# Will this change to a Trainium2 kernel pass its check?

The kernel runs 3 model parts in a row (granite350, mixerl, yuan) on the 8 cores of one Trainium2 chip. It is written with Tile and Bass and kept as a source tree under src/, which a build step joins into one file. The check builds it, runs it in the instruction-level simulator with the race detector on, and compares the outputs with a reference. The source before the change passes.

## The change

~~~diff
--- a/src/granite350/mlp.py
+++ b/src/granite350/mlp.py
@@ -103,7 +103,7 @@
 def output(S, nc, k, e):
     m, own = k.g, rows(e, True)
     k.y0_ready = []
-    for n, (line, eng) in enumerate(((S.dve, nc.vector), (S.pool, nc.gpsimd))):
+    for n, (line, eng) in enumerate((((S.dve, nc.vector), (S.pool, nc.gpsimd))[e], (S.pool, nc.gpsimd))):
         half = slice(512 * n, 512 * n + 512)
         k.y0_ready.append((line, line.settle(eng.tensor_tensor(m.y0[own, half], m.got[own, half], m.x1[own, half], op=ALU.add))))
         S.leave(line, m.y0, m.got, m.x1)
--- a/src/mixerl/channels.py
+++ b/src/mixerl/channels.py
@@ -51,12 +51,12 @@
 def first(S, nc, k):
     m, c, ar = k.m, k.consts, k.arena
     k.hT_ready = {}
-    scaled = yuan_fold.scale(S, nc, k, range(4, 8))
     for j in C.FIRST:
         came, power = factor(S, nc, k, j)
         S.pe.wait(S.dve, came)
         warm.keep(S, nc, k, 5, 10)
         turn(S, nc, k, j, norm(S, nc, k, j, power))
+    scaled = yuan_fold.scale(S, nc, k, range(4, 8))
     normed = norm(S, nc, k, 2, factor(S, nc, k, 2)[1])
     S.dve.wait(S.act, scaled)
     yuan_fold.add(S, nc, k, range(4, 8))
--- a/src/mixerl/order.py
+++ b/src/mixerl/order.py
@@ -16,14 +16,13 @@
         mlp.late_up(S, nc, k)
         S.pool.mark(nc.gpsimd.tensor_copy(k.consts.ident32[:], k.consts.ident[:]))
         S.leave(S.pool, k.consts.ident, k.consts.ident32)
-    k.stream.batch("y_in011", sent=(m.hn, g.y0))
+    k.stream.batch("y_in010", sent=(m.hn, g.y0))
     with section("mixer_tokens") as S:
         tokens.run(S, nc, k)
     for out, src in zip(m.x2full, m.x2b):
         ex.gather_rows(out, src)
     with section("granite_late_down") as S:
         mlp.late_down(S, nc, k)
-    ex.pair((g.got[mlp.rows(mlp.LATE, True), :], g.part[mlp.rows(mlp.LATE, False), :]))
     warm.waiting(k, 5, 20)
     k.stream.batch("y_in111", sent=m.x2b)
     with section("mixer_channels") as S:
@@ -32,11 +31,11 @@
         ex.scatter(m.got[j], m.part[j])
     with section("mixer_last") as S:
         channels.last(S, nc, k)
-        mlp.output(S, nc, k, mlp.LATE)
         yuan_fold.add(S, nc, k, (2, 3))
     with section("mixer_output") as S:
         output.first(S, nc, k)
     ex.send(m.y1[0][:], m.y1o[0][:], repeat="R p t f -> S p t R f")
+    ex.pair((g.got[mlp.rows(mlp.LATE, True), :], g.part[mlp.rows(mlp.LATE, False), :]))
     k.stream.batch("y_down1", sent=m.y1o[0:1])
     with section("yuan_fold") as S:
         yuan_fold.run(S, nc, k, range(8, 11))
--- a/src/setup.py
+++ b/src/setup.py
@@ -34,9 +34,8 @@
     granite_plan.loads_down(k.stream, k.w)
     yuan_plan.loads_in(k.stream, yw, ((0, 0, 0), (0, 0, 1)))
     mixer_plan.loads(k.stream, mw, "m_tok")
-    yuan_plan.loads_in(k.stream, yw, ((0, 1, 0),))
     mixer_plan.loads(k.stream, mw, "m_down")
-    yuan_plan.loads_in(k.stream, yw, ((0, 1, 1), *((1, g, h) for g in range(2) for h in range(2))))
+    yuan_plan.loads_in(k.stream, yw, ((0, 1, 0), (0, 1, 1), *((1, g, h) for g in range(2) for h in range(2))))
     yuan_plan.loads_down(k.stream, yw)
     k.beats = Beats(tc)
     k.sems = {n: tc.alloc_semaphore(f"in_{n}") for n in ("x", "cos", "sin", "gains", "late", "last", "rows", *k.rows)}
--- a/src/yuan/order.py
+++ b/src/yuan/order.py
@@ -1,3 +1,4 @@
+from src.granite350 import mlp
 from src.mixerl import channels
 from src.mixerl import output as mixer_output
 from src.yuan import config as C
@@ -9,6 +10,8 @@
         hidden.run(S, nc, k)
         for h in range(2):
             hidden.down(S, nc, k, 0, h, first=True)
+    with section("granite_late_output") as S:
+        mlp.output(S, nc, k, mlp.LATE)
     ex.gather(y.y0[:], k.g.y0[:])
     part(k, 0)
     part(k, 1)
--- a/src/yuan/plan.py
+++ b/src/yuan/plan.py
@@ -12,7 +12,7 @@
         rt=at("qr", "rt", [128, 2, 128], F32),
         rb=at("qr", "rb", [128, 256], F32, 1024),
         junk=[at("xs", "junk0", [128, 1024]), at("xo", "junk1", [128, 1024])],
-        hid=at("rope_a", "hid", [128, 6, 256]),
+        hid=at("p", "hid", [128, 6, 256]),
         tg=[at("mixT", f"tg{i}", [128, 256], F32, 1024 * i) for i in range(2)],
         tu=[at("mixN", f"tu{i}", [128, 256], F32, 1024 * i) for i in range(2)],
         sg=[at("x", f"sg{i}", [128, 256], F32, 1024 * i) for i in range(2)],
~~~

## Review

The diff moves the tile hid in src/yuan/plan.py from the slot "rope_a" to the slot "p". Which tiles in src/ are placed in the slots "p" and "rope_a", and where are the slots themselves sized?

~~~text
$ grep -rnE '"p"|"rope_a"|def at\b|at = |\bp=|rope_a=' src
src/common/arena.py:6:    x=2048, y0=2048, hT=2048, rope_a=4096, rope_b=4096, kr=512, v=512, qr=2048, vx=4160, kT=8192, qT=4096, p=4096,
src/common/consts.py:17:        self.gain_parts.append((self.gains[i // 2][:, 8 * (i % 2) : 8 * (i % 2) + 8], src.rearrange(order, p=128, k=8 if "h" not in order else 4)))
src/common/consts.py:28:            yield self.raw[a:b, :], src.rearrange("(k p) -> k p", p=128)
src/granite350/probs.py:5:    at = 0
src/granite350/plan.py:6:    def at(cell, name, shape, dtype=BF, at=0):
src/granite350/plan.py:12:        rope_a=at("rope_a", "rope_a", [128, 1024], F32),
src/granite350/plan.py:21:        p=[at("p", f"p{i}", [128, 512], at=1024 * i) for i in range(4)],
src/granite350/plan.py:27:        x1=at("rope_a", "x1", [128, 1024], F32),
src/granite350/plan.py:36:        sg=[at("p", f"sg{i}", [128, 512], F32, 2048 * i) for i in range(2)],
src/granite350/keys.py:8:    flat = lambda tile, kv: tile[0:64, kv].rearrange("p b t -> p (b t)")
src/build.py:85:        at = f"{path_of(self.name)}:{getattr(n, 'lineno', 0)}"
src/mixerl/plan.py:5:    def at(cell, name, shape, dtype=BF, at=0, wide=False):
src/mixerl/plan.py:30:        (w["w_tu0"].rearrange("(k p) n -> p k n", p=128), lambda t: t[:, 0:1536].rearrange("p (k n) -> p k n", k=3)),
src/mixerl/plan.py:31:        (w["w_td0"].rearrange("(k p) n -> p k n", p=128), lambda t: t[:, 1536:3072].rearrange("p (k n) -> p k n", k=4)),
src/mixerl/plan.py:35:        "m_up": ([128, 8, 512], [(w["w_c0up"].rearrange("(p k) n -> p k n", p=128), lambda t: t[:])]),
src/mixerl/plan.py:36:        "m_down": ([128, 4, 1024], [(w["w_c0down"].rearrange("(k p) n -> p k n", p=128), lambda t: t[:])]),
src/yuan/plan.py:6:    def at(cell, name, shape, dtype=BF, at=0):
src/yuan/plan.py:15:        hid=at("rope_a", "hid", [128, 6, 256]),
~~~

The last result showed p sized 4096, granite p0 to p3 and sg in "p", x1 and rope_a in "rope_a", and hid there before the change. From the src/granite350/plan.py lines 21, 27 and 36: what dtype, offset and slot do x1, got, part, y0 and sg have there, and how is at defined?

~~~text
$ cat -n src/granite350/plan.py | sed -n '1,60p'
1	from types import SimpleNamespace
2	from src.common.arena import RECV
3	from src.common.types import BF, F32
4	ORDER = "(h p k) -> p h k"
5	def tensors(ar):
6	    def at(cell, name, shape, dtype=BF, at=0):
7	        return ar.cell(cell, "g_" + name, shape, dtype, at)
8	    return SimpleNamespace(
9	        x=at("x", "x", [128, 1024]),
10	        y0=at("y0", "y0", [128, 1024]),
11	        hT=at("hT", "hT", [128, 8, 128]),
12	        rope_a=at("rope_a", "rope_a", [128, 1024], F32),
13	        rope_b=at("rope_b", "rope_b", [128, 1024], F32),
14	        kr=at("kr", "kr", [128, 256]),
15	        v=at("v", "v", [128, 256]),
16	        qr=at("qr", "qr", [128, 1024]),
17	        vx=at("vx", "vx", [128, 8, 4, 65]),
18	        kT=at("kT", "kT", [128, 4, 8, 128]),
19	        kTp=ar.place("g_kTp", [128, 4, 6, 128], BF, RECV + 36928),
20	        qT=at("qT", "qT", [128, 4, 8, 4, 16]),
21	        p=[at("p", f"p{i}", [128, 512], at=1024 * i) for i in range(4)],
22	        mixT=at("mixT", "mixT", [128, 2, 4, 128]),
23	        mixN=at("mixN", "mixN", [128, 2, 4, 2, 64]),
24	        small=at("small", "small", [128, 64], F32),
25	        mrow=at("small", "mrow", [128, 16], at=256),
26	        junk0=at("mixT", "junk0", [128, 1024]),
27	        x1=at("rope_a", "x1", [128, 1024], F32),
28	        hidT=at("rope_b", "hidT", [128, 4, 4, 128]),
29	        x1b=at("qr", "x1b", [128, 1024]),
30	        xs=[at(cell, f"xs{e}", [128, 8, 64]) for e, cell in enumerate(("xo", "part"))],
31	        xr=[ar.place(f"g_xr{e}", [128, 8, 64], BF, RECV + 28736 + 1024 * e) for e in range(2)],
32	        xT=[at("hT", "xT0", [128, 8, 128]), at("qT", "xT1", [128, 8, 128], at=2048)],
33	        got=ar.place("g_got", [128, 1024], BF, RECV),
34	        fr=ar.place("g_fr", [128, 1], F32, RECV + 30784),
35	        fo=at("small2", "fo", [128, 1], F32, 448),
36	        sg=[at("p", f"sg{i}", [128, 512], F32, 2048 * i) for i in range(2)],
37	        hid=[at("mixN", f"hid{i}", [128, 512], at=1024 * i) for i in range(2)],
38	        junk=at("qT", "junk", [128, 1024]),
39	        part=at("xs", "part", [128, 1024]),
40	        kall=ar.place("g_kall", [128, 8, 256], BF, RECV),
41	        vall=ar.place("g_vall", [128, 8, 256], BF, RECV + 4096),
42	    )
43	def tile(x, t):
44	    return x.rearrange("p (h c k) -> p h k c", h=2, k=4)[:, t // 4, t % 4, :]
45	def loads(stream, w):
46	    def rows(name, h, cols=slice(0, 1024)):
47	        return w[name].rearrange("(h p k) n -> p h k n", h=2, k=4)[:, h, :, cols]
48	    def narrow(name):
49	        part = (w[name].rearrange("(h p k) n -> p h (k n)", h=2, k=4), lambda t: t[:].rearrange("p (h k) n -> p h (k n)", h=2))
50	        stream.add(name, [128, 8, 256], [part])
51	    def queries(n):
52	        parts = [(rows("w_q", h, slice(512 * n, 512 * n + 512)), lambda t, h=h: t[:, 4 * h : 4 * h + 4, :]) for h in range(2)]
53	        stream.add(f"w_q{n}", [128, 8, 512], parts)
54	    narrow("w_k")
55	    queries(0)
56	    narrow("w_v")
57	    queries(1)
58	    wo = w["w_o"].rearrange("(kp kv g e) n -> kp kv e g n", kp=2, kv=2, g=4)
59	    for kp in range(2):
60	        stream.add(f"w_o{kp}", [128, 4, 1024], [(wo[kp, kv], lambda t, kv=kv: t[64 * kv : 64 * kv + 64]) for kv in range(2)])
~~~

Those lines put x1 over rope_a whole, sg over p whole, part in slot xs, y0 in slot y0 and got at RECV offset 0. The diff's context places junk0 in xs. Which yuan tiles stand in p, rope_a, xs, y0 or at RECV in src/yuan/plan.py?

~~~text
$ cat -n src/yuan/plan.py | sed -n '1,60p'
1	from types import SimpleNamespace
2	from src.common.arena import RECV
3	from src.common.types import BF, F32
4	from src.yuan import config as C
5	def tensors(ar):
6	    def at(cell, name, shape, dtype=BF, at=0):
7	        return ar.cell(cell, "y_" + name, shape, dtype, at)
8	    def recv(at, name, shape):
9	        return ar.place("y_" + name, shape, BF, RECV + at)
10	    return SimpleNamespace(
11	        yT=at("rope_b", "yT", [128, 8, 256]),
12	        rt=at("qr", "rt", [128, 2, 128], F32),
13	        rb=at("qr", "rb", [128, 256], F32, 1024),
14	        junk=[at("xs", "junk0", [128, 1024]), at("xo", "junk1", [128, 1024])],
15	        hid=at("rope_a", "hid", [128, 6, 256]),
16	        tg=[at("mixT", f"tg{i}", [128, 256], F32, 1024 * i) for i in range(2)],
17	        tu=[at("mixN", f"tu{i}", [128, 256], F32, 1024 * i) for i in range(2)],
18	        sg=[at("x", f"sg{i}", [128, 256], F32, 1024 * i) for i in range(2)],
19	        part=[at("kT", f"part{i}", [128, 1024], at=2048 * i) for i in range(4)],
20	        out=[at("vx", f"out{i}", [128, 128], at=3072 + 256 * i) for i in range(4)],
21	        small=at("small", "small", [128, 8], F32),
22	        diag=[at(cell, f"diag{i}", [128, 2, 128], at=a + 512 * (i % 4)) for i in range(5) for cell, a in [(("kT", 6144), ("qr", 0))[i // 4]]],
23	        got=[recv(28736 + 2048 * i, f"got{i}", [128, 8, 128]) for i in range(4)],
24	        y0=recv(36928, "y0all", [128, 7, 1024]),
25	        y2=[recv(2048 * i, f"y2all{i}", [128, 8, 128]) for i in range(4)],
26	    )
27	def loads_in(stream, w, tiles):
28	    for q, g, h in tiles:
29	        rows = w[("w_gate", "w_up")[q]].rearrange("(h p i) n -> h p i n", h=2, i=8)[h]
30	        stream.add(f"y_in{q}{g}{h}", [128, 4, C.OWN], [(rows[:, 4 * g : 4 * g + 4, :], lambda t: t[:])])
31	def loads_down(stream, w):
32	    for i, slot in ((0, 11), (2, 12), (1, 10)):
33	        parts = []
34	        for q in range(2):
35	            a, n = C.HID[2 * i + q]
36	            parts.append((w["w_down"][a : a + n, :], lambda t, q=q, n=n: t[0:n, q, :]))
37	            if n < 128:
38	                parts.append((w["w_down"][0 : 128 - n, :], lambda t, q=q, n=n: t[n:128, q, :]))
39	        stream.add(f"y_down{i}", [128, 2, C.DIM], parts, slot=slot)
~~~

Those lines put yuan junk0 in xs, y2 at RECV and hid in the slot the diff changes. Hazards to close: part in xs sent later, got at RECV, x1 read later, p still holding Granite sg, stream slots re-ordered, y_in010 batch. Which lines of src/ give batches and pairs for these?

~~~text
$ grep -rnE '\.batch\(|ex\.(pair|gather|scatter|send|gather_rows)\(|y0_ready|m\.hid|\.junk|m\.got|g\.got|g\.part|g\.y0|\.sg\[|mlp\.output' src
src/results.py:12:        start(out=rows, in_=y.y0[:, c - 1, :] if c else g.y0[:])
src/setup.py:44:    buffers = [g.kall, g.vall, *g.xr, g.fr, g.got, m.xt, m.ht, *m.x2full, *m.got, *m.y1, *y.got, y.y0, *y.y2]
src/granite350/mlp.py:34:        done.append(S.act.mark(nc.scalar.activation(k.g.sg[n][:], k.arena.bank(BANKS["w_gate"][n]), ACT.Silu, scale=factor(k, e))))
src/granite350/mlp.py:43:        done.append(S.dve.mark(nc.vector.scalar_tensor_tensor(k.g.hid[n][:], bank, factor(k, e), k.g.sg[n][:], op0=ALU.mult, op1=ALU.mult)))
src/granite350/mlp.py:49:    units = m.hid[n][:].rearrange("p (c i) -> p i c", i=4)
src/granite350/mlp.py:52:    return line, line.mark(copy(m.hidT[:, 2 * e + n].rearrange("p k t -> p (k t)"), out[:, 0:512]))
src/granite350/mlp.py:83:    S.leave(S.pe, m.hidT, *m.hid, k.consts.ident, *[k.stream.tiles[f"w_down{h}"] for h in range(2)], *ar.pairs)
src/granite350/mlp.py:84:    S.leave(S.dve, m.xT[0], m.xr[0], m.x1, m.hidT, *m.hid, *m.sg, m.small, *ar.pairs)
src/granite350/mlp.py:85:    S.leave(S.act, m.part, m.hidT, m.small, *ar.pairs)
src/granite350/mlp.py:93:    S.leave(S.pe, *m.hid, k.consts.ident, ar.pairs[2])
src/granite350/mlp.py:94:    S.leave(S.dve, *m.hid, *m.sg, m.small, ar.pairs[1])
src/granite350/mlp.py:95:    S.leave(S.act, m.hidT, ar.pairs[2])
src/granite350/mlp.py:100:    S.leave(S.pe, m.hidT, *[k.stream.tiles[f"w_down{h}"] for h in range(2)], ar.pairs[3])
src/granite350/mlp.py:105:    k.y0_ready = []
src/granite350/mlp.py:108:        k.y0_ready.append((line, line.settle(eng.tensor_tensor(m.y0[own, half], m.got[own, half], m.x1[own, half], op=ALU.add))))
src/granite350/mlp.py:109:        S.leave(line, m.y0, m.got, m.x1)
src/granite350/order.py:13:    k.stream.batch(gains[0], x, "w_k", cos, sin, "w_v")
src/granite350/order.py:21:        ex.send(out[:], src[:], **rows_to_all)
src/granite350/order.py:22:    k.stream.batch("w_q1", sent=(g.kr,))
src/granite350/order.py:23:    k.stream.batch("w_o1", *gains[1:], rows, *own, "w_down1", sent=(g.v,))
src/granite350/order.py:27:    ex.pair((g.xr[0][:], g.xs[0][:]))
src/granite350/order.py:30:    ex.pair((g.xr[1][:], g.xs[1][:]), (g.fr[:], g.fo[:]))
src/granite350/order.py:31:    k.stream.batch("m_down", sent=(*g.xs, g.fo))
src/granite350/order.py:38:    ex.pair((g.got[mlp.rows(mlp.EARLY, True), :], g.part[mlp.rows(mlp.EARLY, False), :]))
src/granite350/front.py:37:    ss = norms.square_sum(S, nc, m.junk0[:], m.x[:], k.ss1)
src/granite350/front.py:40:    S.leave(S.act, m.x, m.junk0)
src/granite350/mixout.py:42:    norms.square_sum(S, nc, m.junk[:], m.x1b[:], k.ss2)
src/granite350/mixout.py:47:    S.leave(S.act, *m.xs, *m.xT, m.x1b, m.junk, m.small, m.mixT, ar.pairs[1])
src/mixerl/output.py:8:            last = nc.tensor.matmul(out[:, 128 * j : 128 * j + 128], lhsT=c.ident[:], rhs=m.got[j][:, q, :], start=j + q == 0, stop=j + q == 8)
src/mixerl/output.py:11:    S.leave(S.pe, *m.got[0:2], c.ident, ar.pairs[bank // 2])
src/mixerl/output.py:15:    reduce.run(S, nc, c.ident, ar.bank(bank)[:, 0:128], [m.got[2][:, q, :] for q in range(8)], m.x2[:, 2, :], m.y1o[1][:])
src/mixerl/output.py:16:    S.leave(S.pe, m.got[2], c.ident, ar.pairs[bank // 2])
src/mixerl/hand.py:9:    norms.layernorm(S, nc, m.hn[0:EARLY, :], g.y0[0:EARLY, :], m.small[0:EARLY, 0:16], C.EPS, norms.half(m.small)[0:EARLY, :], k.y0_ready)
src/mixerl/hand.py:10:    S.leave(S.dve, g.y0, m.hn, m.small)
src/mixerl/order.py:11:        mlp.output(S, nc, k, mlp.EARLY)
src/mixerl/order.py:13:    ex.send(m.ht[:], m.hn[0:EARLY, :], **own)
src/mixerl/order.py:14:    ex.send(m.xt[:], g.y0[0:EARLY, :], **own)
src/mixerl/order.py:19:    k.stream.batch("y_in011", sent=(m.hn, g.y0))
src/mixerl/order.py:23:        ex.gather_rows(out, src)
src/mixerl/order.py:26:    ex.pair((g.got[mlp.rows(mlp.LATE, True), :], g.part[mlp.rows(mlp.LATE, False), :]))
(59 lines in all)
~~~

Those lines show g.got at src/mixerl/order.py 26 and x1, y0, got left at src/granite350/mlp.py 109; the list was cut at 40 of 59. Hazard: y.hid over g.sg in p, x1 and hid order. From the hidden.run call in the diff's src/yuan/order.py hunk: who writes and reads hid, and on which engine?

~~~text
$ cat -n src/yuan/hidden.py | sed -n '1,75p'
1	from src.common.matmul import accumulate
2	from src.common.types import ACT, ALU
3	from src.yuan import config as C
4	from src.yuan import norm
5	RING = (0, 1, 3)
6	def run(S, nc, k):
7	    m, ar = k.y, k.arena
8	    k.hid_done, marks = [], {}
9	    w = [[k.stream.tiles[f"y_in{q}{g}0"] for g in range(2)] for q in range(2)]
10	    def product(b, q):
11	        a, n = C.HID[b]
12	        if b >= 3:
13	            S.pe.wait(S.dve, k.hid_done[b - 3])
14	        out = ar.bank(2 * RING[b % 3] + q)[0:n, 0:256]
15	        for g in range(2):
16	            S.pe.wait(*k.yT_ready[g])
17	            marks[b, q] = accumulate(S, nc, out, [(w[q][g][:, i, a : a + n], m.yT[:, 4 * g + i, :]) for i in range(4)], first=g == 0, last=g == 1)
18	    pad_units(S, nc, k)
19	    S.dve.wait(S.pool, S.pool.n)
20	    for b in range(3):
21	        product(b, 0)
22	    norm.factors(S, nc, k)
23	    for b in range(3):
24	        product(b, 1)
25	    S.dve.wait(S.act, k.rb_ready)
26	    for b, (a, n) in enumerate(C.HID):
27	        gate, up = (ar.bank(2 * RING[b % 3] + q)[0:n, 0:256] for q in range(2))
28	        tg, tu, sg = (x[b % 2][0:n, :] for x in (m.tg, m.tu, m.sg))
29	        S.dve.wait(S.pe, marks[b, 0])
30	        S.act.wait(S.dve, S.dve.mark(nc.vector.tensor_tensor(tg, gate, m.rb[0:n, :], op=ALU.mult)))
31	        s = S.act.mark(nc.scalar.activation(sg, tg, ACT.Silu))
32	        S.dve.wait(S.pe, marks[b, 1])
33	        S.dve.settle(nc.vector.tensor_tensor(tu, up, m.rb[0:n, :], op=ALU.mult))
34	        S.dve.wait(S.act, s)
35	        k.hid_done.append(S.dve.mark(nc.vector.tensor_tensor(m.hid[0:n, b, :], tu, sg, op=ALU.mult)))
36	        if b + 3 < len(C.HID):
37	            for q in range(2):
38	                product(b + 3, q)
39	    pairs = [ar.pairs[i] for i in RING]
40	    S.leave(S.pe, m.yT, *w[0], *w[1], *pairs)
41	    S.leave(S.act, *m.sg, *m.tg)
42	    S.leave(S.dve, m.rb, m.hid, *m.tg, *m.tu, *m.sg, *pairs)
43	def down(S, nc, k, t, h, first=False):
44	    m, ar = k.y, k.arena
45	    last = len(C.HID) - 1
46	    for n, q in enumerate((2 * h, 2 * h + 1)):
47	        bank = ar.bank(4 * (1 - t) + q)
48	        for b in range(last + 1):
49	            w = k.stream.tiles[f"y_down{b // 2}"]
50	            if first:
51	                S.pe.wait(S.dve, k.hid_done[b])
52	            inst = nc.tensor.matmul(bank, lhsT=m.hid[:, b, 128 * t : 128 * t + 128], rhs=w[:, b % 2, 512 * q : 512 * q + 512], start=b == 0, stop=b == last)
53	        line, copy = ((S.act, nc.scalar.copy), (S.dve, nc.vector.tensor_copy))[n]
54	        line.wait(S.pe, S.pe.mark(inst))
55	        line.mark(copy(m.part[2 * t + h][:, 512 * n : 512 * n + 512], bank))
56	    pair = ar.pairs[2 * (1 - t) + h]
57	    S.leave(S.pe, m.hid, *[k.stream.tiles[f"y_down{i}"] for i in range(3)], pair)
58	    S.leave(S.act, m.part[2 * t + h], pair)
59	    S.leave(S.dve, m.part[2 * t + h], pair)
60	def pad_units(S, nc, k):
61	    _zeros(S, nc, k.y.hid[:, 5, :])
62	    S.leave(S.pool, k.y.hid)
63	def _zeros(S, nc, rows):
64	    S.pool.wait(S.pool, S.pool.n)
65	    for a, b in ((32, 64), (64, 128)):
66	        S.pool.settle(nc.gpsimd.memset(rows[a:b], 0.0))
~~~

Those lines show the pool memset of hid block 5, whose own wait in _zeros is on pool alone, and DVE writing hid at line 35 with waits in that section. Whether sg in p has been left by then depends on cell, leave and section of the diff: where are they defined?

~~~text
$ grep -rnE 'def (cell|place|leave|settle|mark|wait|section|batch|pair|add|gather|__enter__|__exit__|send|enter|free|hold|keep)\b|^class |^def |RECV =' src/common
src/common/transpose.py:1:def blocks(S, nc, ident, out, sources):
src/common/warm.py:1:def keep(S, nc, k, bank, count):
src/common/warm.py:4:def beat(S, nc, k, bank, count):
src/common/warm.py:9:def waiting(k, bank, count):
src/common/section.py:1:class Line:
src/common/section.py:4:    def mark(self, inst):
src/common/section.py:8:    def settle(self, inst):
src/common/section.py:11:    def wait(self, line, n):
src/common/section.py:15:class Section:
src/common/section.py:20:    def __enter__(self):
src/common/section.py:24:    def __exit__(self, *exc):
src/common/section.py:29:    def leave(self, line, *tensors):
src/common/section.py:32:class Beats:
src/common/section.py:36:    def section(self, name):
src/common/reduce.py:2:def run(S, nc, ident, bank, parts, residual, out):
src/common/arena.py:9:class Arena:
src/common/arena.py:20:    def place(self, name, shape, dtype, offset):
src/common/arena.py:22:    def cell(self, cell, name, shape, dtype, at=0, wide=False):
src/common/arena.py:31:class Region:
src/common/stream.py:4:class Stream:
src/common/stream.py:9:    def add(self, name, shape, parts, slot=None):
src/common/stream.py:11:    def batch(self, *items, sent=()):
src/common/stream.py:23:    def place(self, name):
src/common/consts.py:3:class Consts:
src/common/matmul.py:1:def accumulate(S, nc, out, pairs, first=True, last=True):
src/common/exchange.py:4:class Exchange:
src/common/exchange.py:8:    def send(self, out, src, **pattern):
src/common/exchange.py:18:    def pair(self, *transfers):
src/common/exchange.py:26:    def gather(self, out, src):
src/common/exchange.py:40:def _flat(ap, dims):
src/common/norms.py:2:def square_sum(S, nc, junk, src, out):
src/common/norms.py:4:def exponent(S, nc, small):
src/common/norms.py:6:def half(small):
src/common/norms.py:9:def power(S, nc, out, in_, scale, eps, half):
src/common/norms.py:12:def rsqrt(S, nc, out, in_, scale, eps, half):
src/common/norms.py:14:def mean_var(S, nc, src, stats, ready=()):
src/common/norms.py:22:def apply(nc, out, src, stats):
src/common/norms.py:24:def layernorm(S, nc, out, src, stats, eps, half, ready=()):
~~~

The definitions begin in src/common/section.py at lines 29 (leave) and 36 (section) and in src/common/arena.py at line 22 (cell). For the p hazard: what do section.py's Line, Section and Beats do?

~~~text
$ cat -n src/common/section.py | sed -n '1,60p'
1	class Line:
2	    def __init__(self, eng, sem):
3	        self.eng, self.sem, self.n, self.met = eng, sem, 0, {}
4	    def mark(self, inst):
5	        inst.then_inc(self.sem, 1)
6	        self.n += 1
7	        return self.n
8	    def settle(self, inst):
9	        self.wait(self, self.mark(inst))
10	        return self.n
11	    def wait(self, line, n):
12	        if n > self.met.get(line, 0):
13	            self.eng.wait_ge(line.sem, n)
14	            self.met[line] = n
15	class Section:
16	    def __init__(self, tc, sems, name):
17	        self.tc, self.name, self.done = tc, name, {}
18	        nc = tc.nc
19	        self.pe, self.act, self.dve, self.pool = (Line(e, s) for e, s in zip((nc.tensor, nc.scalar, nc.vector, nc.gpsimd), sems))
20	    def __enter__(self):
21	        self.body = self.tc.tile_critical(name=self.name, done=self.done)
22	        self.body.__enter__()
23	        return self
24	    def __exit__(self, *exc):
25	        for line in (self.pe, self.act, self.dve, self.pool):
26	            if line.n:
27	                self.done.setdefault((line.sem, line.n), [])
28	        return self.body.__exit__(*exc)
29	    def leave(self, line, *tensors):
30	        if line.n:
31	            self.done.setdefault((line.sem, line.n), []).extend(t[:] for t in tensors)
32	class Beats:
33	    def __init__(self, tc):
34	        self.tc, self.k = tc, 0
35	        self.sets = [[tc.alloc_semaphore(f"{e}{i}") for e in ("pe", "act", "dve", "pool")] for i in range(2)]
36	    def section(self, name):
37	        self.k += 1
38	        return Section(self.tc, self.sets[self.k % 2], name)
~~~

The section lines show leave recording tensors against a count, and two semaphore sets in turn; they did not show whether a later writer waits. From the at in src/mixerl/plan.py line 5: which mixer tiles lie in xs, y0, p, rope_a or RECV 0 to 2048, where g.part, g.y0, hid, x1 and g.got lie with the change?

~~~text
$ cat -n src/mixerl/plan.py | sed -n '1,40p'
1	from types import SimpleNamespace
2	from src.common.arena import RECV
3	from src.common.types import BF, F32
4	def tensors(ar):
5	    def at(cell, name, shape, dtype=BF, at=0, wide=False):
6	        return ar.cell(cell, "m_" + name, shape, dtype, at, wide)
7	    def recv(at, name, shape):
8	        return ar.place("m_" + name, shape, BF, RECV + at)
9	    return SimpleNamespace(
10	        hn=at("x", "hn", [128, 1024]),
11	        hj=[at("kT", f"hj{i}", [128, 1024], at=2048 * i) for i in range(3)],
12	        hT=at("qT", "hT", [128, 8, 384], wide=True),
13	        gc=at("vx", "gc", [128, 4, 384]),
14	        x2b=[at(cell, f"x2b{j}", [128, 140], at=a) for j, (cell, a) in enumerate((("xo", 1056), ("part", 1536), ("hT", 0)))],
15	        part=[at("rope_b", "part0", [128, 8, 128]), at("rope_b", "part1", [128, 8, 128], at=2048), at("hT", "part2", [128, 8, 128])],
16	        gt=at("mixT", "gt", [128, 4, 128]),
17	        h=at("mixT", "h", [128, 3, 128], at=1024),
18	        x2=at("part", "x2", [128, 3, 128], F32),
19	        y1o=[at("kr", "y1o0", [128, 2, 128]), at("v", "y1o1", [128, 128])],
20	        small=at("small2", "small", [128, 64], F32),
21	        b_up=at("small2", "b_up", [128, 4], F32, 256),
22	        xt=recv(8192, "xt", [128, 3, 128]),
23	        ht=recv(8960, "ht", [128, 3, 128]),
24	        x2full=[recv(9728 + 2240 * j, f"x2full{j}", [128, 8, 140]) for j in range(3)],
25	        got=[recv(16448 + 2048 * j, f"got{j}", [128, 8, 128]) for j in range(3)],
26	        y1=[recv(22592, "y1a", [128, 2, 8, 128]), recv(26688, "y1b", [128, 8, 128])],
27	    )
28	def loads(stream, w, *names):
29	    tok = [
30	        (w["w_tu0"].rearrange("(k p) n -> p k n", p=128), lambda t: t[:, 0:1536].rearrange("p (k n) -> p k n", k=3)),
31	        (w["w_td0"].rearrange("(k p) n -> p k n", p=128), lambda t: t[:, 1536:3072].rearrange("p (k n) -> p k n", k=4)),
32	    ]
33	    every = {
34	        "m_tok": ([128, 3072], tok),
35	        "m_up": ([128, 8, 512], [(w["w_c0up"].rearrange("(p k) n -> p k n", p=128), lambda t: t[:])]),
36	        "m_down": ([128, 4, 1024], [(w["w_c0down"].rearrange("(k p) n -> p k n", p=128), lambda t: t[:])]),
37	    }
38	    for name in names:
39	        stream.add(name, *every[name])
~~~

No mixer tile is placed in xs, y0, rope_a or RECV 0 to 8192 there, but m.hT is wide in qT: 8 x 384 x 2 = 6144 bytes against qT's 4096, so 2048 bytes may spill past it. Does src/common/arena.py put p next, and does it order the uses of shared bytes?

~~~text
$ cat -n src/common/arena.py | sed -n '1,60p'
1	from src.common.types import F32, U8
2	SLOT, SLOTS = 8192, 13
3	RING, CONST, RECV, WORK = 0, 106496, 110592, 163328
4	END = 212832
5	CELLS = dict(
6	    x=2048, y0=2048, hT=2048, rope_a=4096, rope_b=4096, kr=512, v=512, qr=2048, vx=4160, kT=8192, qT=4096, p=4096,
7	    mixT=2048, mixN=2048, small=512, small2=512, xs=2080, xo=2080, part=2048,
8	)
9	class Arena:
10	    def __init__(self, nc, stack):
11	        self.nc = nc
12	        self.base = -(-nc.sbuf_base // 32) * 32
13	        stack.enter_context(nc.sbuf_tensor("arena", [128, END], U8))
14	        at, self.cells = WORK, {}
15	        for name, size in CELLS.items():
16	            self.cells[name] = (at, at + size)
17	            at += size
18	        assert at <= END, at
19	        self.pairs = [nc.alloc_psum_tensor(f"pair{i}", [128, 1024], F32) for i in range(4)]
20	    def place(self, name, shape, dtype, offset):
21	        return self.nc.alloc_sbuf_tensor_at(name, list(shape), dtype, offset=self.base + offset)
22	    def cell(self, cell, name, shape, dtype, at=0, wide=False):
23	        a, b = self.cells[cell]
24	        size = 4 if dtype == F32 else 2
25	        for d in shape[1:]:
26	            size *= d
27	        assert wide or a + at + size <= b, (name, at, size)
28	        return self.place(name, shape, dtype, a + at)
29	    def bank(self, i):
30	        return self.pairs[i // 2][:, 512 * (i % 2) : 512 * (i % 2) + 512]
31	class Region:
32	    def __init__(self, arena, start, end):
33	        self.arena, self.at, self.end = arena, start, end
34	    def __call__(self, name, shape, dtype, size):
35	        n = size
36	        for d in shape[1:]:
37	            n *= d
38	        t = self.arena.place(name, shape, dtype, self.at)
39	        self.at += -(-n // 32) * 32
40	        assert self.at <= self.end, (name, self.at, self.end)
41	        return t
~~~

Arena puts p directly after qT, so m.hT reaches 2048 bytes into hid; tiles placed in one cell share its raw bytes, and the assert at line 27 lets only a wide tile run past its cell's end; nothing in this file orders the uses of shared bytes. The order swap of y_in010 and m_down in src/setup.py also moves stream slots, and y_down is fixed to 11, 12, 10. By what rule does each loaded name take its slot, and in what order do the load calls stand?

~~~text
$ grep -rnE 'stream\.add\(|loads|slot|SLOT|self\.next|def narrow|narrow\(|queries\(|for (e|h|n|kp|name|i|q)(, \w+)* in .*:$|stream\.tiles\[|m\.hT|k\.hT' src
src/common/reduce.py:4:    for i, part in enumerate(parts):
src/common/arena.py:2:SLOT, SLOTS = 8192, 13
src/common/arena.py:15:        for name, size in CELLS.items():
src/common/stream.py:1:from src.common.arena import SLOT, SLOTS
src/common/stream.py:9:    def add(self, name, shape, parts, slot=None):
src/common/stream.py:10:        self.plan.append((name, shape, parts, len(self.plan) % SLOTS if slot is None else slot))
src/common/stream.py:24:        _, shape, parts, slot = next(each for each in self.plan if each[0] == name)
src/common/stream.py:26:            self.tiles[name] = self.arena.place(name, shape, BF, SLOT * slot)
src/common/stream.py:31:            name, shape, parts, slot = self.plan[self.n]
src/common/consts.py:23:    def gain_loads(self, a, b):
src/common/consts.py:26:    def row_loads(self):
src/common/consts.py:44:        for i in (1, 2):
src/common/norms.py:15:    for i in range(2):
src/setup.py:32:    granite_plan.loads(k.stream, k.w)
src/setup.py:33:    mixer_plan.loads(k.stream, mw, "m_up")
src/setup.py:34:    granite_plan.loads_down(k.stream, k.w)
src/setup.py:35:    yuan_plan.loads_in(k.stream, yw, ((0, 0, 0), (0, 0, 1)))
src/setup.py:36:    mixer_plan.loads(k.stream, mw, "m_tok")
src/setup.py:37:    yuan_plan.loads_in(k.stream, yw, ((0, 1, 0),))
src/setup.py:38:    mixer_plan.loads(k.stream, mw, "m_down")
src/setup.py:39:    yuan_plan.loads_in(k.stream, yw, ((0, 1, 1), *((1, g, h) for g in range(2) for h in range(2))))
src/setup.py:40:    yuan_plan.loads_down(k.stream, yw)
src/granite350/query.py:12:    w_q, w_v = (k.stream.tiles[n] for n in ("w_q0", "w_v"))
src/granite350/query.py:16:        S.dve.wait(S.pe, accumulate(S, nc, ar.bank(3 + kv)[:, 0:256], [(m.hT[:, i, :], w_q[:, i, cols]) for i in range(8)]))
src/granite350/query.py:21:    S.dve.wait(S.pe, accumulate(S, nc, ar.bank(5)[:, 0:256], [(m.hT[:, i, :], w_v[:, i, :]) for i in range(8)]))
src/granite350/query.py:25:    S.leave(S.pe, m.hT, m.qr, c.ident, c.zeros, *ar.pairs, w_q, w_v)
src/granite350/query.py:26:    S.leave(S.dve, m.hT, m.rope_a, m.rope_b, m.qr, m.qT, m.small, k.cos, k.sin, *ar.pairs)
src/granite350/query.py:35:    wq = k.stream.tiles[f"w_q{n}"]
src/granite350/probs.py:12:    for i, pack in enumerate(PACKS):
src/granite350/probs.py:18:    for i in range(len(PACKS) - lag, len(PACKS)):
src/granite350/mlp.py:13:    for e in (EARLY, LATE):
src/granite350/mlp.py:21:    for h in range(2):
src/granite350/mlp.py:22:        w = k.stream.tiles[f"{name}{h}"]
src/granite350/mlp.py:25:        for n in range(2):
src/granite350/mlp.py:28:    S.leave(S.pe, x, *[k.stream.tiles[f"{name}{h}"] for h in range(2)], k.arena.pairs[BANKS[name][0] // 2])
src/granite350/mlp.py:32:    for n in range(2):
src/granite350/mlp.py:39:    for n in range(2):
src/granite350/mlp.py:55:        w = k.stream.tiles[f"w_down{f}"]
src/granite350/mlp.py:81:    for n in range(2):
src/granite350/mlp.py:83:    S.leave(S.pe, m.hidT, *m.hid, k.consts.ident, *[k.stream.tiles[f"w_down{h}"] for h in range(2)], *ar.pairs)
(126 lines in all)
~~~

Those lines stop at 40 of 126 matches but give the modulo slot rule (stream.py 10) and the order of the load calls before the change (setup.py 32 to 40); yuan's fixed slots stood in the earlier listing (yuan/plan.py 32). Still open: m.hT over hid in p, and scale moved behind the C.FIRST turns in src/mixerl/channels.py. Which engine last reads m.hT, and is it left?

~~~text
$ cat -n src/mixerl/channels.py | sed -n '1,80p'
1	from src.common import norms, transpose, warm
2	from src.common.matmul import accumulate
3	from src.common.types import ACT, BF, F32
4	from src.mixerl import config as C
5	from src.yuan import fold as yuan_fold
6	NORM_BANKS = (6, 7, 0)
7	def factor(S, nc, k, j):
8	    stats = k.m.small[:, 16 * j : 16 * j + 2]
9	    came = S.dve.mark(nc.vector.bn_aggr(stats, k.m.x2full[j][:, :, 128:140].bitcast(F32)))
10	    S.pool.wait(S.dve, came)
11	    return came, norms.rsqrt(S, nc, stats[:, 1:2], stats[:, 1:2], 1.0, C.EPS, norms.half(k.m.small))
12	def norm(S, nc, k, j, powered):
13	    m = k.m
14	    S.dve.wait(S.pool, powered)
15	    return S.dve.mark(norms.apply(nc, m.hj[j][:].rearrange("p (c f) -> p c f", c=8), m.x2full[j][:, :, 0:128], m.small[:, 16 * j : 16 * j + 2]))
16	def turn(S, nc, k, j, normed):
17	    m, c = k.m, k.consts
18	    S.pe.wait(S.dve, normed)
19	    out = k.arena.bank(NORM_BANKS[j]).bitcast(BF)
20	    cols = m.hj[j][:].rearrange("p (q i) -> p i q", i=8)
21	    t = transpose.blocks(S, nc, c.ident, [out[:, 128 * i : 128 * i + 128] for i in range(8)], [cols[:, i, :] for i in range(8)])
22	    line, copy = ((S.act, nc.scalar.copy), (S.dve, nc.vector.tensor_copy))[j > 0]
23	    line.wait(S.pe, t)
24	    k.hT_ready[j] = (line, line.mark(copy(m.hT[:, :, 128 * j : 128 * j + 128], out.rearrange("p (i t) -> p i t", i=8))))
25	def up(S, nc, k, group):
26	    m, ar = k.m, k.arena
27	    w = k.stream.tiles["m_up"]
28	    for j in group:
29	        S.pe.wait(*k.hT_ready[j])
30	    cols = slice(128 * group[0], 128 * group[-1] + 128)
31	    k.gelu_done = []
32	    for n in range(4):
33	        out = ar.bank(n)[:, 0 : 128 * len(group)]
34	        t = accumulate(S, nc, out, [(w[:, i, 128 * n : 128 * n + 128], m.hT[:, i, cols]) for i in range(8)])
35	        S.act.wait(S.pe, t)
36	        k.gelu_done.append(S.act.mark(nc.scalar.activation(m.gc[:, n, cols], out, ACT.Gelu_apprx_tanh, bias=m.b_up[:, n : n + 1])))
37	def down(S, nc, k, j):
38	    m, ar = k.m, k.arena
39	    w = k.stream.tiles["m_down"]
40	    for mark in k.gelu_done:
41	        S.pe.wait(S.act, mark)
42	    for n in range(2):
43	        out = ar.bank(4 + 2 * (j % 2) + n)
44	        t = accumulate(S, nc, out, [(m.gc[:, q, 128 * j : 128 * j + 128], w[:, q, 512 * n : 512 * n + 512]) for q in range(4)])
45	        line, copy = ((S.act, nc.scalar.copy), (S.dve, nc.vector.tensor_copy))[n]
46	        line.wait(S.pe, t)
47	        line.mark(copy(m.part[j][:, 4 * n : 4 * n + 4, :], out.rearrange("p (c f) -> p c f", c=4)))
48	    S.leave(S.pe, m.gc, w, ar.pairs[2 + j % 2])
49	    S.leave(S.act, m.part[j], ar.pairs[2 + j % 2])
50	    S.leave(S.dve, m.part[j], ar.pairs[2 + j % 2])
51	def first(S, nc, k):
52	    m, c, ar = k.m, k.consts, k.arena
53	    k.hT_ready = {}
54	    scaled = yuan_fold.scale(S, nc, k, range(4, 8))
55	    for j in C.FIRST:
56	        came, power = factor(S, nc, k, j)
57	        S.pe.wait(S.dve, came)
58	        warm.keep(S, nc, k, 5, 10)
59	        turn(S, nc, k, j, norm(S, nc, k, j, power))
60	    normed = norm(S, nc, k, 2, factor(S, nc, k, 2)[1])
61	    S.dve.wait(S.act, scaled)
62	    yuan_fold.add(S, nc, k, range(4, 8))
63	    up(S, nc, k, C.FIRST)
64	    S.pe.wait(S.act, k.gelu_done[0])
65	    turn(S, nc, k, 2, normed)
66	    yuan_fold.scale(S, nc, k, (2, 3))
67	    for j in C.FIRST:
68	        down(S, nc, k, j)
69	    k.gelu_done = []
70	    S.leave(S.pe, m.hT, c.ident, c.zeros, k.stream.tiles["m_up"], *ar.pairs[0:2], *m.hj)
71	    S.leave(S.act, m.hT, m.gc, m.b_up, *ar.pairs[0:2])
72	    S.leave(S.dve, *m.x2full, m.hT, m.small, *ar.pairs[0:2], *m.hj)
73	    S.leave(S.pool, m.small)
74	def last(S, nc, k):
75	    m, ar = k.m, k.arena
76	    k.hT_ready = {j: (S.act, 0) for j in C.LAST}
77	    up(S, nc, k, C.LAST)
78	    k.gelu_done = []
79	    nc.scalar.preload_act_table(ACT.Silu)
80	    S.leave(S.pe, m.hT, m.gc, k.stream.tiles["m_up"], *ar.pairs[0:2])
~~~

PE reads m.hT in up and leaves it at src/mixerl/channels.py 70 and 80, ACT and DVE at 71 and 72. Still open: the later LATE pair into g.got, at RECV 0 with y2. From the pair, send and gather definitions listed in src/common/exchange.py: what counts the arrivals, and what guards a receive buffer?

~~~text
$ cat -n src/common/exchange.py | sed -n '1,60p'
1	from concourse import mybir
2	from concourse.replica_groups import get_cc_xor_peer_info
3	from src.common.types import ALL, I32
4	class Exchange:
5	    def __init__(self, tc, stack, buffers, count):
6	        self.tc, self.k = tc, 0
7	        self.cc = stack.enter_context(tc.collective(replica_groups=ALL, shared_outs=[b[:] for b in buffers], sems=count))
8	    def send(self, out, src, **pattern):
9	        sem = self._next()
10	        inc = self.cc.remote_dma_broadcast_einops(out, src, remote_sem=sem, **pattern)
11	        self.cc.wait_inc(sem, inc, acquire=[out])
12	    def gather_rows(self, out, src):
13	        src = src[:].bitcast(I32)
14	        out, src = (_flat(t, n) for t, n in ((out[:].bitcast(I32), 2), (src, 1)))
15	        self.send(out, src, repeat="R p f -> S p R f")
16	    def scatter(self, out, src):
17	        self.send(out[:], _flat(src[:], 1), rearrange="R p (S f) -> S p R f")
18	    def pair(self, *transfers):
19	        transfers = [(self._next(), *(_flat(t, 1) for t in each)) for each in transfers]
20	        for arm in self.tc.SwitchCoreId([mybir.EngineType.Pool], n=128):
21	            peer = get_cc_xor_peer_info(arm.logical % 128, 1)
22	            for sem, out, src in transfers:
23	                self.cc.remote_dma(out.bitcast(I32), src.bitcast(I32), remote_sem=sem, pid=peer.peer_pid, routing_id=peer.peer_routing_id, dma_engine_mask=peer.peer_dma_mask)
24	        for sem, out, src in transfers:
25	            self.cc.wait_inc(sem, bin(peer.peer_dma_mask).count("1"), acquire=[out])
26	    def gather(self, out, src):
27	        sem = self._next()
28	        for arm in self.tc.SwitchCoreId([mybir.EngineType.Pool], n=128):
29	            core = arm.logical % 128
30	            rank = core % 8
31	            if rank:
32	                peer = get_cc_xor_peer_info(core, rank)
33	                self.cc.remote_dma(out[:, rank - 1, :], src, remote_sem=sem, pid=peer.peer_pid, routing_id=peer.peer_routing_id, dma_engine_mask=peer.peer_dma_mask)
34	            else:
35	                masks = [get_cc_xor_peer_info(core + r, r).peer_dma_mask for r in range(1, 8)]
36	                self.cc.wait_inc(sem, sum(bin(m).count("1") for m in masks), acquire=[out])
37	    def _next(self):
38	        self.k += 1
39	        return self.cc.sems[self.k - 1]
40	def _flat(ap, dims):
41	    names = "abcd"[: len(ap.shape) - 1]
42	    kept, merged = names[: dims - 1], names[dims - 1 :]
43	    return ap.rearrange(f"p {' '.join(names)} -> p {' '.join(kept)} ({' '.join(merged)})") if len(merged) > 1 else ap
~~~

Exchange lines show a fresh semaphore per transfer (37 to 39) with the received tile acquired by its wait; they did not show queue order between cores. Open points are Tile's own handling of overlaps and the order of a peer's y2 against g.got. Does the changed kernel pass the check?

## Verdict

1. The change delays the LATE pair until after the send of m.y1[0] in src/mixerl/order.py, moves the LATE output into a section behind yuan_hidden, moves hid to p, swaps y_in010 with m_down in the load order, and moves scale behind the C.FIRST turns.
2. x1 fills rope_a (granite350/plan.py 27), where hid lay (yuan/plan.py 15). The later x1 read would have met hid; with hid in p it does not. hid takes 6 x 256 x 2 = 3072 of p's 4096 bytes.
3. p held g.sg (plan.py 36), which DVE leaves at mlp.py 94, and m.hT, 6144 bytes from qT's start, reaching 2048 bytes into p (arena.py 6). PE leaves m.hT at channels.py 70 and 80. hidden comes later in program order; Tile likely orders its pool and DVE writes after these. Its rule was not read, so this weighs most and stays open.
4. g.part in xs and g.got at RECV 0 meet no mixer tile in mixerl/plan.py 10 to 26. Yuan junk0 in xs and y2 at RECV come later. Each transfer takes its own semaphore (exchange.py 37 to 39). A peer's y2 likely follows this core's y0 send; open.
5. Slots follow the load index modulo 13 (stream.py 10), with y_down fixed at 11, 12, 10. The swap likely exchanges two adjacent slots outside those; granite350/plan.py past line 60 was not read.
6. scaled is still waited on by DVE before add (channels.py 61). The kernel likely passes.

Forecast: passes.

## The check

~~~text
tile_stack_granite350_mixerl_yuan.py: 42 modules, 1472 lines
Relative error of output 0 in the simulator: 1.542e-03
Relative error of output 1 in the simulator: 3.785e-03
Relative error of output 2 in the simulator: 4.881e-03
1 passed
~~~

## What the pass rests on

The check passed, with relative errors 1.542e-03, 3.785e-03 and 4.881e-03. Safety appears to rest on hid lying in p while x1 waits in rope_a. From the diff's src/yuan/order.py hunk: does the section with mlp.output stand after hidden.run and the first downs, and does hid stay read after it?

~~~text
$ cat -n src/yuan/order.py | sed -n '1,45p'
1	from src.granite350 import mlp
2	from src.mixerl import channels
3	from src.mixerl import output as mixer_output
4	from src.yuan import config as C
5	from src.yuan import hidden, norm, output
6	def run(k):
7	    nc, m, y, ex, section = k.nc, k.m, k.y, k.ex, k.beats.section
8	    with section("yuan_hidden") as S:
9	        norm.turn(S, nc, k)
10	        hidden.run(S, nc, k)
11	        for h in range(2):
12	            hidden.down(S, nc, k, 0, h, first=True)
13	    with section("granite_late_output") as S:
14	        mlp.output(S, nc, k, mlp.LATE)
15	    ex.gather(y.y0[:], k.g.y0[:])
16	    part(k, 0)
17	    part(k, 1)
18	    product(k, 2)
19	    out(k, 0)
20	    product(k, 3)
21	    out(k, 1)
22	    out(k, 2)
23	    with section("mixer_down2") as S:
24	        channels.down(S, nc, k, 2)
25	    ex.scatter(m.got[2], m.part[2])
26	    out(k, 3)
27	    with section("mixer_output2") as S:
28	        mixer_output.last(S, nc, k, bank=0)
29	    ex.gather_rows(m.y1[1], m.y1o[1])
30	def product(k, i):
31	    t, h = C.UNITS[i]
32	    with k.beats.section(f"yuan_down{h}") as S:
33	        hidden.down(S, k.nc, k, t, h)
34	    part(k, i)
35	def part(k, i):
36	    k.ex.scatter(k.y.got[i], k.y.part[i])
37	def out(k, i):
38	    with k.beats.section(f"yuan_output{i}") as S:
39	        output.run(S, k.nc, k, i)
40	    k.ex.gather_rows(k.y.y2[i], k.y.out[i])
~~~

The yuan_hidden section (lines 8 to 12) writes and reads hid, the section granite_late_output (13 to 14) then reads x1, and product (30 to 33) issues further downs that read hid. What does the check report once hid lies in rope_a again, with everything else as it passed?

Placing hid in p keeps x1 whole in rope_a until mlp.output reads it in granite_late_output, behind yuan_hidden. Back in rope_a, hid takes 6 x 256 x 2 = 3072 of x1's 128-partition 4096-byte rows (granite350/plan.py 27). The pool memset in pad_units and the DVE product at hidden.py 35 then write over x1 first. The tensor_tensor at mlp.py 108 should read bytes last written through hid, so the check should report a bad read of x1, with no race, since the sections are likely ordered.

~~~diff
--- a/src/yuan/plan.py
+++ b/src/yuan/plan.py
@@ -12,7 +12,7 @@
         rt=at("qr", "rt", [128, 2, 128], F32),
         rb=at("qr", "rb", [128, 256], F32, 1024),
         junk=[at("xs", "junk0", [128, 1024]), at("xo", "junk1", [128, 1024])],
-        hid=at("p", "hid", [128, 6, 256]),
+        hid=at("rope_a", "hid", [128, 6, 256]),
         tg=[at("mixT", f"tg{i}", [128, 256], F32, 1024 * i) for i in range(2)],
         tu=[at("mixN", f"tu{i}", [128, 256], F32, 1024 * i) for i in range(2)],
         sg=[at("x", f"sg{i}", [128, 256], F32, 1024 * i) for i in range(2)],
~~~

Bad read: the run should stop with a "potentially conflicting with" message on g_x1 against y_hid, at the tensor_tensor of src/granite350/mlp.py line 108, on the pool engine; the build likely goes through.

~~~text
tile_stack_granite350_mixerl_yuan.py: 42 modules, 1472 lines
E   concourse.bass_interp.WorkerFailure: Worker process crashed during simulation: 1 (exit code 1), 2 (exit code 1), 3 (exit code 1), 4 (exit code 1), 5 (exit code 1), 6 (exit code 1), 7 (exit code 1), 8 (exit code 1)
E   Worker 1 raised RuntimeError: Attempt to read data for sbuf tensor timed_kernel/g_x1_115 (id: 28) accessed memory that's potentially conflicting with
E     - timed_kernel/y_hid_169 (debug: Some(OpDebugInfo(OpDebugInfoData { op_name: None, tensorizer_id: None, filename: Some("tile_stack_granite350_mixerl_yuan.py"), lineno: Some(55), bass_funcname: Some("common_arena__Arena.place"), kernel_name: Some("test_tile_stack_granite350_mixerl_yuan:timed_kernel"), 
E    [len(self.mem_ids) = 153]
E   caused by RuntimeError: in instruction I-2685: OpDebugInfo(OpDebugInfoData { op_name: None, tensorizer_id: None, filename: Some("tile_stack_granite350_mixerl_yuan.py"), lineno: Some(917), bass_funcname: Some("granite350_mlp__output"), kernel_name: Some("test_tile_stack_granite350_mixerl_yuan:timed_kernel"), 
E   (The other workers' errors are in this exception's `raised`, and on stderr.)
1 failed
~~~

## Why

In the changed kernel, mlp.output reads x1 for the LATE rows in granite_late_output, behind yuan_hidden, which writes hid. x1 fills rope_a in src/granite350/plan.py, and the change puts hid in p, so x1 keeps its bytes. With hid alone put back in rope_a, the run failed: a read of g_x1 in granite350_mlp__output was reported as potentially conflicting with y_hid. The runs do not isolate what orders hid's writes behind m.hT and g.sg, whose bytes it reuses in p, nor the effects of the later pair, the output's engine change, the load swap and the moved scale. In these versions, x1 and hid sharing rope_a held where the LATE output came before yuan_hidden and failed where it came after, while hid in p held with the later output.

Read before the verdict: src/granite350/plan.py:1-60, src/yuan/plan.py:1-60, src/yuan/hidden.py:1-75, src/common/section.py:1-60, src/mixerl/plan.py:1-40, src/common/arena.py:1-60, src/mixerl/channels.py:1-80, src/common/exchange.py:1-60.
